# Will this change to a Trainium2 kernel pass its check?

The kernel runs 3 model parts in a row (whispe, codegen350, persimmon) on the 8 cores of one Trainium2 chip. It is written with Tile and Bass and kept as a source tree under src/, which a build step joins into one file. The check builds it, runs it in the instruction-level simulator with the race detector on, and compares the outputs with a reference. The source before the change passes.

## The change

~~~diff
--- a/src/codegen350/setup.py
+++ b/src/codegen350/setup.py
@@ -6,14 +6,14 @@
 class State:
     pass
 def load_small(env, const):
-    st, small = State(), env.nc.scalar
+    st = State()
     w = lambda n: env.ins["codegen350_" + n]
     sec = env.stream.section("codegen_small")
-    st.rows, st.spans = load_rows(const, sec, {k: w(k) for k in ("g_a", "b_a", "b_up", "b_down")}, "c", small)
+    st.rows, st.spans = load_rows(const, sec, {k: w(k) for k in ("g_a", "b_a", "b_up", "b_down")}, "c", None)
     st.tables = {}
     for n in ("cos", "sin"):
         st.tables[n] = const.tile([P, C.TT, C.ROTATED // 2], BF16, name=f"{n}_rows")
-        sec.add(st.tables[n], st.tables[n][:], w(n).rearrange("(t p) j -> p t j", p=P), small)
+        sec.add(st.tables[n], st.tables[n][:], w(n).rearrange("(t p) j -> p t j", p=P), None)
     sec.issue()
     return st
 def load(env, st):
--- a/src/common/consts.py
+++ b/src/common/consts.py
@@ -15,7 +15,7 @@
         self.minus_half = pool.tile([P, 4], F32, name="minus_half")
         nc.vector.memset(self.minus_half[:], -0.5)
     def warm(self, env, n, bank=7):
-        ps = env.arena.bank(bank, [P, 512], F32, "warm")
+        ps = env.arena.bank(bank, [P, 512], F32, "warm") if n else None
         for _ in range(n):
             env.nc.tensor.matmul(ps[:], self.zeros[:, :P], self.zeros[:], start=True, stop=True)
 def make_pair_swap(env, pool, ident, heads, head_dim, rotated):
--- a/src/common/softmax.py
+++ b/src/common/softmax.py
@@ -28,7 +28,7 @@
     def divide(self, u):
         nc = self.env.nc
         nc.vector.reciprocal(u.inv[:], u.total[:])
-        nc.gpsimd.tensor_scalar(u.p[:], u.p[:], u.inv[:], 1.0, op0=ALU.mult, op1=ALU.mult)
+        nc.vector.tensor_scalar(u.p[:], u.p[:], u.inv[:], None, op0=ALU.mult)
     def turn(self, u):
         nc = self.env.nc
         turned = self.turns.take([P, u.tiles, P], BF16)
@@ -43,11 +43,12 @@
     def mix(self, u):
         for rt in range(u.tiles):
             self.env.nc.tensor.matmul(u.out()[u.e, :], u.v[:, rt, u.e], u.pt[:, rt, :], start=rt == 0, stop=rt == u.tiles - 1)
-    def run(self, units, after):
+    def run(self, units, after, warm=None):
         n = len(units)
         for i in range(-2, n + 1):
             if i + 2 < n:
                 self.score(units[i + 2])
+            self.env.consts.warm(self.env, (warm or {}).get(i, 0))
             if 0 <= i + 1 < n:
                 self.exp(units[i + 1])
             if 0 <= i < n:
--- a/src/persimmon/finish.py
+++ b/src/persimmon/finish.py
@@ -17,7 +17,7 @@
 def finish(env, st, tt, bank):
     nc, box = env.nc, env.exchange.inbox
     ps = env.arena.bank(bank, [P, C.COLS], F32, "p_sum")
-    total(env, ps[:], box.parts[2 - tt], env.consts.ident)
+    total(env, ps[:], box.parts[1 + tt], env.consts.ident)
     nc.vector.tensor_tensor(st.y2[:, tt, :], ps[:], st.resid[:, tt, :], op=ALU.add)
     whole = box.h[tt][:].rearrange("p r k i -> p r (k i)")
     out = env.outs[2][tt * P : (tt + 1) * P, :].rearrange("p (r c) -> p r c", r=RANKS)
--- a/src/persimmon/mlp.py
+++ b/src/persimmon/mlp.py
@@ -8,7 +8,7 @@
         pos = ring.take([P, C.TOKENS], F32)
         env.nc.scalar.activation(pos[:], ps, ACT.Relu, bias=st.b_up[:, t : t + 1])
         env.nc.vector.tensor_tensor(st.hid[:, t, :], pos[:], pos[:], op=ALU.mult)
-    return hidden(env, Banks(env.arena, (0, 1, 2, 3), "p_up"), st.w_up[:, : C.KH, :], lambda kt: env.exchange.inbox.h[2][:, :, kt, :], C.HT, square_relu)
+    return hidden(env, Banks(env.arena, (4, 5, 6), "p_up"), st.w_up[:, : C.KH, :], lambda kt: env.exchange.inbox.h[2][:, :, kt, :], C.HT, square_relu)
 def down(env, st, tt):
     nc, x = env.nc, env.exchange
     banks = Banks(env.arena, (4, 5, 0, 1), "p_dn")
@@ -23,5 +23,5 @@
         else:
             nc.vector.tensor_copy(dst, src)
         yield
-    x.scatter(x.inbox.parts[2 - tt][:], part[:].rearrange("p s c -> p (s c)"))
+    x.scatter(x.inbox.parts[1 + tt][:], part[:].rearrange("p s c -> p (s c)"))
 
--- a/src/persimmon/setup.py
+++ b/src/persimmon/setup.py
@@ -5,11 +5,11 @@
 class State:
     pass
 def load_small(env, const):
-    st, small = State(), env.nc.scalar
+    st = State()
     w = lambda n: env.ins["persimmon_" + n]
     sec = env.stream.section("persimmon_small")
-    st.rows, st.spans = load_rows(const, sec, {k: w(k) for k in ("g_m", "b_m", "b_up")}, "p", small)
-    st.b_down_row = load_row(const, sec, w("b_down"), "p_b_down_row", small)
+    st.rows, st.spans = load_rows(const, sec, {k: w(k) for k in ("g_m", "b_m", "b_up")}, "p", None)
+    st.b_down_row = load_row(const, sec, w("b_down"), "p_b_down_row", None)
     sec.issue()
     return st
 def load(env, st):
--- a/src/schedule.py
+++ b/src/schedule.py
@@ -26,23 +26,22 @@
     w_setup.place(env, w)
     with env.tc.manual_schedule():
         env.consts.warm(env, 26)
-        w_setup.turn(env, w, const)
-        c_setup.turn(env, c, const, pool)
-        p_setup.turn(env, p, const)
-        att = whispe_front(env, pool, w)
+        att = whispe_front(env, const, pool, w)
         w_setup.place_hidden(env, w)
         whispe_attention(env, const, pool, w, att)
-        whispe_mlp(env, const, pool, w, c)
+        whispe_mlp(env, const, pool, w, c, p)
         codegen(env, const, pool, w, c, p)
         persimmon(env, p, c)
 def part(env, n):
     return env.arena.place(f"part{n % 2}", [P, RANKS, 256], BF16)
-def whispe_front(env, pool, w):
+def whispe_front(env, const, pool, w):
     norm, project = w_norm.NormIn(env, w, pool), w_qkv.Project(env, w)
     for tt in range(3):
         norm.moments(tt)
     for third in range(3):
         norm.turn(third)
+        if third == 0:
+            w_setup.turn(env, w, const)
         norm.affine(third)
         for tt in range(2 * third + 3, min(6, 2 * third + 5)):
             norm.moments(tt)
@@ -64,38 +63,53 @@
     merge = w_merge.merge(env, w, pool, 0)
     play(merge, att, merge, att, merge)
     drain(att)
-def whispe_mlp(env, const, pool, w, c):
-    weave(chain(w_mlp.up(env, w, 1), w_mlp.down(env, w, 1, part(env, 0))), w_merge.merge(env, w, pool, 2), first=2)
+def whispe_mlp(env, const, pool, w, c, p):
+    weave(chain(w_mlp.up(env, w, 1), w_mlp.down(env, w, 1, part(env, 0))), w_merge.merge(env, w, pool, 2), first=1)
+    c_setup.turn(env, c, const, pool)
     c_setup.place(env, c)
     fold = c_setup.fold(env, c, const)
-    weave(w_mlp.up(env, w, 0), fold)
-    box = {}
-    to_codegen = lambda b, bank: chain(lambda: box.update(s=w_mlp.finish(env, w, b, bank)), lambda: c_norm.norm_in(env, c, pool, w.y0, b, box["s"]))
-    weave(chain(w_mlp.down(env, w, 0, part(env, 1)), w_mlp.up(env, w, 2)), to_codegen(1, 6))
+    play(fold)
+    weave(w_mlp.up(env, w, 0), chain(fold))
+    norm = codegen_norm(env, pool, w, c, 1, 6)
+    play((norm, 2))
+    weave(w_mlp.down(env, w, 0, part(env, 1)), norm)
+    p_setup.turn(env, p, const)
+    weave(w_mlp.up(env, w, 2), fold)
     drain(fold)
-    weave(w_mlp.down(env, w, 2, part(env, 0)), to_codegen(0, 7))
+def codegen_norm(env, pool, w, c, b, bank):
+    sums = w_mlp.finish(env, w, b, bank)
+    yield
+    yield from c_norm.norm_in(env, c, pool, w.y0, b, sums)
 def codegen(env, const, pool, w, c, p):
     project = c_qkv.Project(env, c, pool)
-    drain(project.run(1), project.queries(1), c_mlp.up(env, c, 1), project.run(0))
+    fold = p_setup.fold(env, p, const)
+    norm = codegen_norm(env, pool, w, c, 0, 7)
+    play((norm, 2))
+    weave(chain(project.run(1), project.queries(1)), norm)
+    weave(c_mlp.up(env, c, 1), fold)
+    drain(project.run(0))
     down = [c_mlp.Down(env, c, b, part(env, b)) for b in (0, 1)]
     weave(c_attention.attention(env, c, pool, 1), down[1].mlp())
     drain(down[1].attention())
-    w_mlp.finish(env, w, 2, 7)
-    weave(chain(project.queries(0), c_mlp.up(env, c, 0)), p_setup.fold(env, p, const))
-    weave(c_attention.attention(env, c, pool, 0), down[0].mlp())
-    sums = c_mlp.finish(env, c, 1, 1)
+    weave(w_mlp.down(env, w, 2, part(env, 0)), fold)
+    sums = c_mlp.finish(env, c, 1, 7)
     p_setup.place(env, p)
     y1 = c.y1[:, :, 32:64]
-    drain(p_norm.norm_in(env, p, pool, y1, sums))
+    weave(p_norm.norm_in(env, p, pool, y1, sums), project.queries(0))
     p_finish.send_residual(env, p, y1)
+    drain(fold, c_mlp.up(env, c, 0))
+    w_mlp.finish(env, w, 2, 6)
+    att = c_attention.attention(env, c, pool, 0)
+    play((att, 2))
+    weave(p_mlp.up(env, p), att)
     w_mlp.rows_out(env, w, 0)
-    drain(down[0].attention())
+    drain(down[0].mlp(), down[0].attention())
 def persimmon(env, p, c):
-    drain(p_mlp.up(env, p))
+    p_finish.residual(env, p, 6)
+    drain(p_mlp.down(env, p, 0))
     c_mlp.finish(env, c, 0, 6)
     c_mlp.rows_out(env, c, 7)
-    p_finish.residual(env, p, 6)
-    drain(p_mlp.down(env, p, 0), p_mlp.down(env, p, 1))
+    drain(p_mlp.down(env, p, 1))
     p_finish.finish(env, p, 0, 2)
     p_finish.finish(env, p, 1, 3)
 
--- a/src/whispe/attention.py
+++ b/src/whispe/attention.py
@@ -22,5 +22,5 @@
             nc.vector.tensor_scalar(out, src, st.cols.col("b_v"), None, op0=ALU.add)
             if first:
                 env.exchange.scatter(env.exchange.inbox.mix[b][:], st.mix[b][:].rearrange("p s i -> p (s i)"))
-    return pipe.run(units, after)
+    return pipe.run(units, after, {-1: 4, 0: 5, 1: 2, 2: 2, 3: 1, 4: 1})
 
--- a/src/whispe/setup.py
+++ b/src/whispe/setup.py
@@ -16,11 +16,11 @@
     st.g_a, st.b_a = (const.tile([P, C.KT], BF16, name=f"w_{n}") for n in ("g_a", "b_a"))
     for n in ("g_a", "b_a"):
         sec.add(getattr(st, n), getattr(st, n)[:], w(n).rearrange("(p t) -> p t", t=C.KT), nc.scalar)
-    st.rows, st.spans = load_rows(const, sec, {k: w(k) for k in ("b_q", "b_k", "b_v", "g_m", "b_m", "b_up", "b_o", "b_down")}, "w", nc.scalar)
     for n in ("w_k", "w_q", "w_v"):
         t = a.place(f"w.{n}", [P, C.KT, P], BF16)
         sec.add(t, t[:], w(n).rearrange("(p t) n -> p t n", t=C.KT))
         setattr(st, n, t)
+    st.rows, st.spans = load_rows(const, sec, {k: w(k) for k in ("b_q", "b_k", "b_v", "g_m", "b_m", "b_up", "b_o", "b_down")}, "w", None)
     st.own = a.place("w.own", [C.OWN, C.DIM], BF16)
     own = [bass.ds(env.rank * C.BLOCK + b * C.BLOCK * RANKS, C.BLOCK) for b in range(C.BLOCKS)]
     sec.group(st.own, [(st.own[b * C.BLOCK : (b + 1) * C.BLOCK, :], w("x")[own[b], :]) for b in range(C.BLOCKS)])
~~~

## Review

The diff reorders almost every stage in src/schedule.py, swaps persimmon parts indices and moves persimmon's up projection to banks 4, 5 and 6. Starting from the hunk in src/schedule.py: what order does the unchanged schedule use around those calls?

~~~text
$ cat -n src/schedule.py | sed -n '1,80p'
1	from src.codegen350 import attention as c_attention
2	from src.codegen350 import mlp as c_mlp
3	from src.codegen350 import norm_in as c_norm
4	from src.codegen350 import qkv as c_qkv
5	from src.codegen350 import setup as c_setup
6	from src.common.env import BF16, P, RANKS
7	from src.common.exchange import Exchange
8	from src.common.order import chain, drain, play, weave
9	from src.common.stream import Stream
10	from src.persimmon import finish as p_finish
11	from src.persimmon import mlp as p_mlp
12	from src.persimmon import norm_in as p_norm
13	from src.persimmon import setup as p_setup
14	from src.whispe import attention as w_attention
15	from src.whispe import merge as w_merge
16	from src.whispe import mlp as w_mlp
17	from src.whispe import norm_in as w_norm
18	from src.whispe import qkv as w_qkv
19	from src.whispe import setup as w_setup
20	def run(env, stack, const, pool):
21	    env.stream = Stream(env)
22	    w, c, p = w_setup.load(env, const), c_setup.load_small(env, const), p_setup.load_small(env, const)
23	    c_setup.load(env, c)
24	    p_setup.load(env, p)
25	    env.exchange = Exchange(env, stack, 24)
26	    w_setup.place(env, w)
27	    with env.tc.manual_schedule():
28	        env.consts.warm(env, 26)
29	        w_setup.turn(env, w, const)
30	        c_setup.turn(env, c, const, pool)
31	        p_setup.turn(env, p, const)
32	        att = whispe_front(env, pool, w)
33	        w_setup.place_hidden(env, w)
34	        whispe_attention(env, const, pool, w, att)
35	        whispe_mlp(env, const, pool, w, c)
36	        codegen(env, const, pool, w, c, p)
37	        persimmon(env, p, c)
38	def part(env, n):
39	    return env.arena.place(f"part{n % 2}", [P, RANKS, 256], BF16)
40	def whispe_front(env, pool, w):
41	    norm, project = w_norm.NormIn(env, w, pool), w_qkv.Project(env, w)
42	    for tt in range(3):
43	        norm.moments(tt)
44	    for third in range(3):
45	        norm.turn(third)
46	        norm.affine(third)
47	        for tt in range(2 * third + 3, min(6, 2 * third + 5)):
48	            norm.moments(tt)
49	        project.turned("k", third)
50	        if third < 2:
51	            project.turned("q", third)
52	            project.values(third)
53	    att = w_attention.attention(env, w, pool, (1, 0, 2))
54	    play(att)
55	    project.values(2)
56	    project.turned("q", 2)
57	    w_merge.turn_input(env, w)
58	    return att
59	def whispe_attention(env, const, pool, w, att):
60	    fold = w_setup.fold(env, w, const)
61	    play((att, 2), fold, att, (fold, 2), att, (fold, 2), att, (fold, 2), att, (fold, 2), att)
62	    merge = w_merge.merge(env, w, pool, 1)
63	    play(att, merge, att, merge, att, merge, (att, 2))
64	    merge = w_merge.merge(env, w, pool, 0)
65	    play(merge, att, merge, att, merge)
66	    drain(att)
67	def whispe_mlp(env, const, pool, w, c):
68	    weave(chain(w_mlp.up(env, w, 1), w_mlp.down(env, w, 1, part(env, 0))), w_merge.merge(env, w, pool, 2), first=2)
69	    c_setup.place(env, c)
70	    fold = c_setup.fold(env, c, const)
71	    weave(w_mlp.up(env, w, 0), fold)
72	    box = {}
73	    to_codegen = lambda b, bank: chain(lambda: box.update(s=w_mlp.finish(env, w, b, bank)), lambda: c_norm.norm_in(env, c, pool, w.y0, b, box["s"]))
74	    weave(chain(w_mlp.down(env, w, 0, part(env, 1)), w_mlp.up(env, w, 2)), to_codegen(1, 6))
75	    drain(fold)
76	    weave(w_mlp.down(env, w, 2, part(env, 0)), to_codegen(0, 7))
77	def codegen(env, const, pool, w, c, p):
78	    project = c_qkv.Project(env, c, pool)
79	    drain(project.run(1), project.queries(1), c_mlp.up(env, c, 1), project.run(0))
80	    down = [c_mlp.Down(env, c, b, part(env, b)) for b in (0, 1)]
~~~

The old order runs the three whispe up projections and both codegen norms inside whispe_mlp, with part(env, 1) placed before part(env, 0) is reused. Hazards opened: inbox parts counts once scatters are reordered, reuse of part0 and part1 while a scatter reads them, banks 4 to 7 shared between woven generators, and arena placement. The import of Exchange points here: how do src/common/exchange.py scatters and receives order and count?

~~~text
$ cat -n src/common/exchange.py | sed -n '1,80p'
1	from concourse import mybir
2	from concourse.libnrt import PhysicalAddress, get_dma_mask_from_physical, logical_to_physical_core_id
3	from src.common.env import BF16, P, RANKS
4	GROUPS = [list(range(RANKS))]
5	class Inbox:
6	    def __init__(self, env):
7	        a, nc = env.arena, env.nc
8	        self.mix = [a.place(f"in.mix{b}", [P, RANKS, 32], BF16) for b in range(3)]
9	        self.h = [a.place(f"in.h{b}", [P, RANKS, 8, 32], BF16) for b in range(3)]
10	        self.parts = [a.place(f"in.parts{b}", [P, RANKS, 256], BF16) for b in range(3)]
11	        self.cols = a.place("in.cols", [P, RANKS, 2, 32], BF16)
12	        self.y0 = nc.dram_tensor("y0_all", [768, 1024], BF16)
13	        self.y1 = nc.dram_tensor("y1_all", [512, 1024], BF16)
14	    def all(self):
15	        return [*self.mix, *self.h, *self.parts, self.cols, self.y0, self.y1]
16	class Exchange:
17	    def __init__(self, env, stack, sems):
18	        self.env, self.inbox, self.used = env, Inbox(env), 0
19	        self.cc = stack.enter_context(env.tc.collective(replica_groups=GROUPS, shared_outs=[t[:] for t in self.inbox.all()], sems=sems))
20	    def _slot(self):
21	        self.used += 1
22	        return self.cc.sems[self.used - 1]
23	    def gather(self, every, mine):
24	        slot = self._slot()
25	        inc = self.cc.remote_dma_broadcast_einops(every, mine, remote_sem=slot, repeat="R p f -> S p R f")
26	        self.cc.wait_inc(slot, inc, acquire=[every])
27	    def scatter(self, every, mine):
28	        slot = self._slot()
29	        inc = self.cc.remote_dma_broadcast_einops(every, mine, remote_sem=slot, rearrange="R p (S f) -> S p R f")
30	        self.cc.wait_inc(slot, inc, acquire=[every])
31	    def to_zero(self, whole, slot_of, mine, store):
32	        sem = self._slot()
33	        for arm in self.arms(mybir.EngineType.Pool):
34	            rank = arm.logical % RANKS
35	            me, zero = (logical_to_physical_core_id(x, arm.node_id_4, trn_type="TRN2") for x in (arm.logical, arm.logical - rank))
36	            to = PhysicalAddress.from_phys(zero)
37	            self.cc.remote_dma(slot_of(rank), mine, remote_sem=sem, pid=to.pnc, routing_id=to.rid, dma_engine_mask=get_dma_mask_from_physical(me, zero))
38	            if rank == 0:
39	                self.cc.wait_inc(sem, arrivals(), acquire=[whole])
40	        for arm in self.arms(mybir.EngineType.SP):
41	            if arm.logical % RANKS == 0:
42	                store()
43	    def arms(self, engine):
44	        return self.env.tc.SwitchCoreId([engine], n=256)
45	def arrivals():
46	    phys = [logical_to_physical_core_id(x, 0, trn_type="TRN2") for x in range(RANKS)]
47	    return sum(bin(get_dma_mask_from_physical(p, phys[0])).count("1") for p in phys)
~~~

src/common/exchange.py lines 20-30 give each gather or scatter its own slot, so counts do not mix between them; but lines 8-13 hold three parts buffers reused by peers, which a remote write may overwrite. The parts swap in the diff makes that decisive: which src lines write or read inbox buffers?

~~~text
$ grep -rnE '\.scatter\(|\.gather\(|to_zero\(|box\.(parts|h|cols|mix|y0|y1)' src
src/common/exchange.py:31:    def to_zero(self, whole, slot_of, mine, store):
src/whispe/mlp.py:8:    return hidden(env, Banks(env.arena, banks, "w_up"), st.w_up, lambda kt: env.exchange.inbox.h[b][:, :, kt, :], C.HT, gelu)
src/whispe/mlp.py:12:    env.exchange.scatter(env.exchange.inbox.parts[b][:], part[:].rearrange("p s f -> p (s f)"))
src/whispe/mlp.py:16:    total(env, ps.rearrange("p k i -> p (k i)"), env.exchange.inbox.parts[b], env.consts.ident)
src/whispe/mlp.py:20:    nc, y0 = env.nc, env.exchange.inbox.y0
src/whispe/mlp.py:27:    env.exchange.to_zero(y0[:, :], lambda r: by_core[r], rows[:], lambda: nc.sync.dma_start(env.outs[0][:, :], y0[:, :]))
src/whispe/merge.py:16:            nc.tensor.matmul(y[:, ct, :], st.w_o[:, r, ct * P : (ct + 1) * P], box.mix[b][:, r, :], start=r == 0, stop=r == C.KT - 1)
src/whispe/merge.py:21:    env.exchange.gather(box.h[b][:].rearrange("p r k i -> p r (k i)"), st.h2_own[b][:].rearrange("p k i -> p (k i)"))
src/whispe/attention.py:24:                env.exchange.scatter(env.exchange.inbox.mix[b][:], st.mix[b][:].rearrange("p s i -> p (s i)"))
src/persimmon/norm_in.py:5:    env.exchange.gather(env.exchange.inbox.h[2][:].rearrange("p r k i -> p r (k i)"), st.xn_own[:].rearrange("p k i -> p (k i)"))
src/persimmon/mlp.py:11:    return hidden(env, Banks(env.arena, (0, 1, 2, 3), "p_up"), st.w_up[:, : C.KH, :], lambda kt: env.exchange.inbox.h[2][:, :, kt, :], C.HT, square_relu)
src/persimmon/mlp.py:26:    x.scatter(x.inbox.parts[2 - tt][:], part[:].rearrange("p s c -> p (s c)"))
src/persimmon/finish.py:7:    env.exchange.scatter(env.exchange.inbox.cols[:].rearrange("p r k i -> p r (k i)"), st.twice[:].rearrange("p h k i -> p (h k i)"))
src/persimmon/finish.py:10:    nc.gpsimd.tensor_copy(st.x_flat[:].rearrange("p k (r i) -> p k r i", i=C.BLOCK), env.exchange.inbox.cols[:].rearrange("p r k i -> p k r i"))
src/persimmon/finish.py:20:    total(env, ps[:], box.parts[2 - tt], env.consts.ident)
src/persimmon/finish.py:22:    whole = box.h[tt][:].rearrange("p r k i -> p r (k i)")
src/persimmon/finish.py:24:    env.exchange.to_zero(box.h[tt][:], lambda r: whole[:, r, :], st.y2[:, tt, :], lambda: nc.sync.dma_start(out, whole))
src/codegen350/norm_in.py:7:    env.exchange.gather(env.exchange.inbox.h[b][:].rearrange("p r k i -> p r (k i)"), st.h_own[:, b, :, :].rearrange("p k i -> p (k i)"))
src/codegen350/mlp.py:10:    return hidden(env, Banks(env.arena, (0, 1), "c_up"), st.w_up, lambda kt: env.exchange.inbox.h[b][:, :, kt, :], C.HT, gelu)
src/codegen350/mlp.py:21:        x.scatter(x.inbox.parts[self.b][:], self.part[:].rearrange("p s f -> p (s f)"))
src/codegen350/mlp.py:24:    total(env, ps.rearrange("p k i -> p (k i)"), env.exchange.inbox.parts[b], env.consts.ident)
src/codegen350/mlp.py:28:    nc, y1 = env.nc, env.exchange.inbox.y1
src/codegen350/mlp.py:35:    env.exchange.to_zero(y1[:, :], lambda r: by_core[r], rows[:], lambda: nc.sync.dma_start(env.outs[1][:, :], y1[:, :]))
src/codegen350/qkv.py:12:            nc.tensor.matmul(ps[:], st.w_kqv[:, kt, n * P : (n + 1) * P], self.env.exchange.inbox.h[b][:, :, kt, :], start=kt == 0, stop=kt == C.KT - 1)
~~~

The diff changes the calls around p_setup.place and moves the part(env, 0) call of whispe block 2 in src/schedule.py, so SBUF sharing matters too: where are arena offsets set in src?

~~~text
$ grep -rnE '"part0"|part0|in\.parts|"w\.own"|def place|def bank|in\.h|c\.y1' src
src/schedule.py:88:    y1 = c.y1[:, :, 32:64]
src/common/arena.py:17:_IN = _row(_end(_W3), *[(f"in.mix{b}", 512) for b in BLOCKS], *[(f"in.h{b}", 4096) for b in BLOCKS], *[(f"in.parts{b}", 4096) for b in BLOCKS], ("in.cols", 1024))
src/common/arena.py:21:              *[(f"c.p{i}", 1024) for i in range(2)], *[(f"c.pt{i}", 1024) for i in range(2)], ("c.y1", 1024))
src/common/arena.py:22:_PART = _row(_FRONT["w.h"][0], ("part0", 4096), ("part1", 4096), ("w.rows", 2048), ("c.rows", 2048))
src/common/arena.py:23:_BACK = _row(_end(_FRONT), *[(f"w.mix{b}", 512) for b in BLOCKS], ("w.x1", 3072), *[(f"w.h2_own{b}", 512) for b in BLOCKS], ("w.y0", 1536), ("w.own", 2048))
src/common/arena.py:30:    def place(self, name, shape, dtype):
src/common/arena.py:37:    def bank(self, first, shape, dtype, name):
src/common/stream.py:13:    def place(self, name, dram):
src/common/exchange.py:9:        self.h = [a.place(f"in.h{b}", [P, RANKS, 8, 32], BF16) for b in range(3)]
src/common/exchange.py:10:        self.parts = [a.place(f"in.parts{b}", [P, RANKS, 256], BF16) for b in range(3)]
src/whispe/setup.py:24:    st.own = a.place("w.own", [C.OWN, C.DIM], BF16)
src/whispe/setup.py:31:def place(env, st):
src/whispe/setup.py:40:def place_hidden(env, st):
src/persimmon/setup.py:31:def place(env, st):
src/build.py:181:    def place(name):
src/codegen350/setup.py:56:def place(env, st):
src/codegen350/setup.py:63:    st.y1 = a.place("c.y1", [P, C.KT, C.OWN], BF16)
~~~

The list is complete: parts[1] is filled by whispe 1, codegen 1 and now persimmon 0; parts[2] by whispe 2 and persimmon 1. src/common/arena.py lines 17-23 lay tiles on a fixed map, and w.own, c.y1 and part0 appear there. Which tiles overlap in bytes, and how does bank hand out PSUM?

~~~text
$ cat -n src/common/arena.py | sed -n '1,62p'
1	from concourse import mybir
2	BANK, FLOAT32 = 2048, mybir.dt.float32
3	BLOCKS = range(3)
4	def _row(base, *items):
5	    out = {}
6	    for name, size in items:
7	        out[name] = (base, size)
8	        base += size
9	    return out
10	def _end(row):
11	    return max(a + n for a, n in row.values())
12	_W1 = _row(0, ("w.w_k", 2048), ("w.w_q", 2048), ("w.w_v", 2048), ("w.w_o", 16384), ("w.w_up", 8192), ("w.w_down", 8192))
13	_W2 = _row(_end(_W1), ("c.w_kqv", 6144), ("c.w_o", 2048), ("c.w_up", 8192), ("c.w_down", 8192))
14	_W3 = _row(_end(_W2), ("p.w_up", 32768), ("p.w_down", 32768))
15	_HID = _row(0, *[(f"w.hid{b}", 2048) for b in BLOCKS])
16	_P_ACT = _row(_W1["w.w_o"][0], ("p.hid", 4096), ("p.resid", 2048), ("p.xn_own", 512), ("p.twice", 1024))
17	_IN = _row(_end(_W3), *[(f"in.mix{b}", 512) for b in BLOCKS], *[(f"in.h{b}", 4096) for b in BLOCKS], *[(f"in.parts{b}", 4096) for b in BLOCKS], ("in.cols", 1024))
18	_FRONT = _row(_end(_IN), *[(f"w.x{t}", 2048) for t in range(6)], ("w.q", 1536), ("w.k", 1536), ("w.v", 1536), ("w.h", 12288))
19	_SOFT = _row(_end(_IN), *[(f"w.p{i}", 1536) for i in BLOCKS], *[(f"w.pt{i}", 1536) for i in BLOCKS])
20	_C_ACT = _row(_end(_IN), ("c.h_own", 1024), ("c.resid", 2048), ("c.q", 1024), ("c.k", 1024), ("c.v", 1024), ("c.mix", 1024), ("c.hid", 4096),
21	              *[(f"c.p{i}", 1024) for i in range(2)], *[(f"c.pt{i}", 1024) for i in range(2)], ("c.y1", 1024))
22	_PART = _row(_FRONT["w.h"][0], ("part0", 4096), ("part1", 4096), ("w.rows", 2048), ("c.rows", 2048))
23	_BACK = _row(_end(_FRONT), *[(f"w.mix{b}", 512) for b in BLOCKS], ("w.x1", 3072), *[(f"w.h2_own{b}", 512) for b in BLOCKS], ("w.y0", 1536), ("w.own", 2048))
24	_P_BACK = _row(_end(_FRONT), ("p.x_flat", 1024), ("p.y2", 1024), ("p.pos0", 1024), ("p.pos1", 1024))
25	PLAN = {**_W1, **_W2, **_W3, **_HID, **_P_ACT, **_IN, **_FRONT, **_SOFT, **_C_ACT, **_PART, **_BACK, **_P_BACK}
26	class Arena:
27	    def __init__(self, env, stack):
28	        self.sbuf = stack.enter_context(env.tc.tile_pool(name="arena", bufs=1))
29	        self.psum = stack.enter_context(env.tc.psum_pool(name="banks", bufs=1))
30	    def place(self, name, shape, dtype):
31	        at, size = PLAN[name]
32	        n = {"bfloat16": 2, "float32": 4}[dtype.name]
33	        for d in shape[1:]:
34	            n *= d
35	        assert n <= size, (name, n, size)
36	        return self.sbuf.tile(list(shape), dtype, name=name.replace(".", "_"), offset=at)
37	    def bank(self, first, shape, dtype, name):
38	        return self.psum.tile(list(shape), dtype, name=name, tag=f"bank{first}_{name}", offset=first * BANK)
39	    def norm_bank(self, first, name):
40	        both = self.bank(first, [128, 320], FLOAT32, name)
41	        return both[:, :256].rearrange("p (k i) -> p k i", k=8), both[:, 256:].rearrange("p (j i) -> p j i", j=2)
42	class Banks:
43	    def __init__(self, arena, firsts, name):
44	        self.arena, self.firsts, self.name, self.n = arena, firsts, name, 0
45	    def take(self, shape, dtype):
46	        first = self.firsts[self.n % len(self.firsts)]
47	        self.n += 1
48	        return self.arena.bank(first, shape, dtype, self.name)
49	class Ring:
50	    def __init__(self, arena, names):
51	        self.arena, self.names, self.n = arena, names, 0
52	    def take(self, shape, dtype):
53	        self.n += 1
54	        return self.arena.place(self.names[(self.n - 1) % len(self.names)], shape, dtype)
~~~

src/codegen350/mlp.py lines 10-35 appeared in the list of inbox users, where Down and finish read part and parts. Which banks do Down.mlp, Down.attention and finish use?

~~~text
$ cat -n src/codegen350/mlp.py | sed -n '1,36p'
1	from src.common.arena import Banks
2	from src.common.env import ACT, ALU, BF16, P, RANKS
3	from src.common.mlp import Partial, hidden, total
4	from src.codegen350 import config as C
5	def _cols(b):
6	    return slice(b * C.SPAN, (b + 1) * C.SPAN)
7	def up(env, st, b):
8	    def gelu(t, ps):
9	        env.nc.scalar.activation(st.hid[:, t, _cols(b)], ps, ACT.Gelu_apprx_tanh, bias=st.bias[:, 3 + t : 4 + t])
10	    return hidden(env, Banks(env.arena, (0, 1), "c_up"), st.w_up, lambda kt: env.exchange.inbox.h[b][:, :, kt, :], C.HT, gelu)
11	class Down:
12	    def __init__(self, env, st, b, part):
13	        self.env, self.st, self.b, self.part = env, st, b, part
14	        self.sum = Partial(env, Banks(env.arena, (4, 5, 6, 7), "c_dn"), part, C.KT, ("dve", "act"))
15	    def mlp(self):
16	        st = self.st
17	        return self.sum.add([(st.w_down[:, ht, :], st.hid[:, ht, _cols(self.b)]) for ht in range(C.HT)], True, False)
18	    def attention(self):
19	        st, x = self.st, self.env.exchange
20	        yield from self.sum.add([(st.w_o[:, 0, :], st.mix[:, _cols(self.b)])], False, True)
21	        x.scatter(x.inbox.parts[self.b][:], self.part[:].rearrange("p s f -> p (s f)"))
22	def finish(env, st, b, bank):
23	    ps, sums = env.arena.norm_bank(bank, "c_sum")
24	    total(env, ps.rearrange("p k i -> p (k i)"), env.exchange.inbox.parts[b], env.consts.ident)
25	    env.nc.vector.tensor_tensor(st.y1[:, :, b * C.BLOCK : (b + 1) * C.BLOCK], ps, st.resid[:, b, :, :], op=ALU.add)
26	    return sums
27	def rows_out(env, st, bank):
28	    nc, y1 = env.nc, env.exchange.inbox.y1
29	    ps = env.arena.bank(bank, [C.OWN, C.DIM], BF16, "c_rows")
30	    for kt in range(C.KT):
31	        nc.tensor.transpose(ps[:, kt * P : (kt + 1) * P], st.y1[:, kt, :], env.consts.ident[:])
32	    rows = env.arena.place("c.rows", [C.OWN, C.DIM], BF16)
33	    nc.scalar.copy(rows[:], ps[:])
34	    by_core = y1[:, :].rearrange("(b r i) n -> r b i n", r=RANKS, i=C.BLOCK)
35	    env.exchange.to_zero(y1[:, :], lambda r: by_core[r], rows[:], lambda: nc.sync.dma_start(env.outs[1][:, :], y1[:, :]))
~~~

src/common/arena.py lines 18-24 show two conflicts: p.x_flat, p.y2 and the pos tiles lie over w.mix and w.x1, while w_mlp.finish for block 2 now follows p_setup.place; and part(env, 0) for whispe block 2 is now placed after codegen took part0. Who places and uses those tiles?

~~~text
$ grep -rnE '\.place\(|x1\b|x_flat|y2\b|Ring\(|resid|Partial|self\.part\b|\.own\b' src
src/schedule.py:26:    w_setup.place(env, w)
src/schedule.py:39:    return env.arena.place(f"part{n % 2}", [P, RANKS, 256], BF16)
src/schedule.py:69:    c_setup.place(env, c)
src/schedule.py:87:    p_setup.place(env, p)
src/schedule.py:90:    p_finish.send_residual(env, p, y1)
src/schedule.py:97:    p_finish.residual(env, p, 6)
src/common/arena.py:16:_P_ACT = _row(_W1["w.w_o"][0], ("p.hid", 4096), ("p.resid", 2048), ("p.xn_own", 512), ("p.twice", 1024))
src/common/arena.py:20:_C_ACT = _row(_end(_IN), ("c.h_own", 1024), ("c.resid", 2048), ("c.q", 1024), ("c.k", 1024), ("c.v", 1024), ("c.mix", 1024), ("c.hid", 4096),
src/common/arena.py:23:_BACK = _row(_end(_FRONT), *[(f"w.mix{b}", 512) for b in BLOCKS], ("w.x1", 3072), *[(f"w.h2_own{b}", 512) for b in BLOCKS], ("w.y0", 1536), ("w.own", 2048))
src/common/arena.py:24:_P_BACK = _row(_end(_FRONT), ("p.x_flat", 1024), ("p.y2", 1024), ("p.pos0", 1024), ("p.pos1", 1024))
src/common/arena.py:54:        return self.arena.place(self.names[(self.n - 1) % len(self.names)], shape, dtype)
src/common/stream.py:15:        return self.env.arena.place(name, [P, k // P, n], BF16)
src/common/stream.py:24:        tile = self.stream.place(name, dram)
src/common/mlp.py:12:class Partial:
src/common/mlp.py:14:        self.env, self.part, self.tiles, self.engines = env, part, tiles, engines
src/common/mlp.py:31:        dst = self.part[:, :, 2 * pair * BLOCK : (2 * pair + 2) * BLOCK].rearrange("p s (j i) -> p j s i", j=2)
src/common/exchange.py:8:        self.mix = [a.place(f"in.mix{b}", [P, RANKS, 32], BF16) for b in range(3)]
src/common/exchange.py:9:        self.h = [a.place(f"in.h{b}", [P, RANKS, 8, 32], BF16) for b in range(3)]
src/common/exchange.py:10:        self.parts = [a.place(f"in.parts{b}", [P, RANKS, 256], BF16) for b in range(3)]
src/common/exchange.py:11:        self.cols = a.place("in.cols", [P, RANKS, 2, 32], BF16)
src/whispe/mlp.py:3:from src.common.mlp import Partial, hidden, total
src/whispe/mlp.py:11:    yield from Partial(env, Banks(env.arena, banks, "w_dn"), part, C.KT, ("dve", "act")).add(terms, True, True)
src/whispe/mlp.py:17:    env.nc.vector.tensor_tensor(st.y0[:, :, own], ps, st.x1[:, :, own], op=ALU.add)
src/whispe/mlp.py:24:    rows = env.arena.place("w.rows", [C.OWN, C.DIM], BF16)
src/whispe/setup.py:13:    st.x = [a.place(f"w.x{tt}", [P, C.DIM], BF16) for tt in range(C.TT)]
src/whispe/setup.py:21:        t = a.place(f"w.{n}", [P, C.KT, P], BF16)
src/whispe/setup.py:24:    st.own = a.place("w.own", [C.OWN, C.DIM], BF16)
src/whispe/setup.py:26:    sec.group(st.own, [(st.own[b * C.BLOCK : (b + 1) * C.BLOCK, :], w("x")[own[b], :]) for b in range(C.BLOCKS)])
src/whispe/setup.py:33:    st.h = a.place("w.h", [P, C.KT, C.TOKENS], BF16)
src/whispe/setup.py:34:    st.q, st.k = (a.place(f"w.{n}", [P, C.TOKENS], BF16) for n in "qk")
src/whispe/setup.py:35:    st.v = a.place("w.v", [P, C.TT, P], BF16)
src/whispe/setup.py:36:    st.mix = [a.place(f"w.mix{b}", [P, RANKS, C.BLOCK], BF16) for b in blocks]
src/whispe/setup.py:37:    st.x1 = a.place("w.x1", [P, C.KT, C.OWN], F32)
src/whispe/setup.py:38:    st.h2_own = [a.place(f"w.h2_own{b}", [P, C.KT, C.BLOCK], BF16) for b in blocks]
src/whispe/setup.py:39:    st.y0 = a.place("w.y0", [P, C.KT, C.OWN], BF16)
src/whispe/setup.py:41:    st.hid = [env.arena.place(f"w.hid{b}", [P, C.HT, C.SPAN], BF16) for b in range(C.BLOCKS)]
src/whispe/merge.py:8:        nc.tensor.transpose(ps[:, kt, :], st.own[:, kt * P : (kt + 1) * P], env.consts.ident[: C.OWN, : C.OWN])
src/whispe/merge.py:9:    nc.vector.tensor_tensor(st.x1[:], ps[:], st.cols.col("b_o").unsqueeze(2).broadcast_to([P, C.KT, C.OWN]), op=ALU.add)
src/whispe/merge.py:18:    nc.vector.tensor_tensor(near[:], y, st.x1[:, :, own], op=ALU.add)
src/whispe/merge.py:19:    nc.vector.tensor_tensor(st.x1[:, :, own], y, st.x1[:, :, own], op=ALU.add)
(77 lines in all)
~~~

src/common/arena.py line 36 passes an explicit offset to a pool tile. Which lines of the library decide what happens when a new tile is placed over an older one that still has later accesses?

~~~text
$ grep -rnE 'offset.*overlap|overlap.*(tile|release)|released|use.after|def release|manual_schedule|stale' lib/concourse
(library or docs, not printed)
~~~

src/whispe/mlp.py line 17 reads st.x1 in finish, and the codegen part0 clash stands. Which page or line under docs says what a later placement over an older tile waits for, and when the older one counts as released?

~~~text
$ grep -rnE 'overlap|[Rr]eleased|last (use|access|reader)|explicit offset|offset=|[Dd]eadlock|slot' docs
(library or docs, not printed)
~~~

The printed part of the search for .place( shows no file of persimmon, although src/schedule.py line 87 calls p_setup.place and its new position precedes w_mlp.finish for block 2. Which tiles does src/persimmon/setup.py place there, and do x_flat and y2 belong to them?

~~~text
$ cat -n src/persimmon/setup.py | sed -n '1,45p'
1	from src.common.env import ALU, BF16, F32, P
2	from src.common.fold import fold_bias, fold_twice
3	from src.common.vectors import load_row, load_rows, spread_row, turn_rows
4	from src.persimmon import config as C
5	class State:
6	    pass
7	def load_small(env, const):
8	    st, small = State(), env.nc.scalar
9	    w = lambda n: env.ins["persimmon_" + n]
10	    sec = env.stream.section("persimmon_small")
11	    st.rows, st.spans = load_rows(const, sec, {k: w(k) for k in ("g_m", "b_m", "b_up")}, "p", small)
12	    st.b_down_row = load_row(const, sec, w("b_down"), "p_b_down_row", small)
13	    sec.issue()
14	    return st
15	def load(env, st):
16	    w = lambda n: env.ins["persimmon_" + n]
17	    sec = env.stream.section("persimmon")
18	    for n in ("w_up", "w_down"):
19	        setattr(st, n, sec.weight(f"p.{n}", w(n), 8))
20	    sec.issue(depth=3)
21	def turn(env, st, const):
22	    st.cols = turn_rows(env, const, env.arena.bank(7, [P, 128], BF16, "cols"), st.rows, st.spans, "p")
23	    st.b_down = spread_row(env, const, env.arena.bank(7, [P, C.COLS], F32, "spread")[:], st.b_down_row, "p_b_down")
24	def fold(env, st, const):
25	    ps = env.arena.bank(7, [P, C.HT], F32, "fold")
26	    fold_bias(env, ps, st.w_up, st.cols.exact("b_m"))
27	    st.b_up = const.tile([P, C.HT], F32, name="p_b_up")
28	    env.nc.vector.tensor_tensor(st.b_up[:], ps[:], st.cols.col("b_up"), op=ALU.add)
29	    yield
30	    yield from fold_twice(env, st.w_up, st.cols.col("g_m"))
31	def place(env, st):
32	    a = env.arena
33	    st.hid = a.place("p.hid", [P, C.HT, C.TOKENS], BF16)
34	    st.resid = a.place("p.resid", [P, C.TT, C.COLS], F32)
35	    st.xn_own = a.place("p.xn_own", [P, C.KH, C.BLOCK], BF16)
36	    st.twice = a.place("p.twice", [P, 2, C.KH, C.BLOCK], BF16)
37	    st.x_flat = a.place("p.x_flat", [P, 2, C.TOKENS], BF16)
38	    st.y2 = a.place("p.y2", [P, C.TT, C.COLS], BF16)
~~~

p_setup.place takes x_flat and y2 at src/persimmon/setup.py lines 37-38; y2 spans bytes 1024 to 2048 of its row and w.x1 starts at 1536, so they share 512 bytes. docs/SKILL.md lines 167-169 point to the programming-models page 02-tile.md. What rule does it give for tiles at an explicit offset?

~~~text
$ grep -rnE 'offset=|same bytes|manual_schedule|first write waits|Deadlock detected|after it was|older tile|earlier tile' docs/programming-models/02-tile.md
grep: docs/programming-models/02-tile.md: No such file or directory
~~~

The last search gave no answer: the page is not at the path it named. The rule decides both whether whispe block 2 can take part0 over codegen part0 and whether w.x1 can be read after y2. Which lines under docs or its subfolders speak of a tile with offset and of use after a newer overlapping tile?

~~~text
$ grep -rnE '.{0,300}(\.tile\([^)]*offset=|`offset=|[Oo]verlapping tile|shares? bytes|same bytes|other bytes).{0,500}' docs
(library or docs, not printed)
~~~

docs/trainium-docs/programming-models/02-tile.md line 48, cut off in print, says that hand-placed tiles may overlap and that the first write to a tile is held back until the last use of those tiles that were written earlier on the same bytes; placement alone therefore likely does no harm. That settles part0 and w.x1 as likely safe. Bank use inside qkv, norm and attention code was not read and stays open. Does the changed kernel pass the check?

## Verdict

1. The change reorders codegen and persimmon stages, swaps persimmon parts buffers, adds warm matmuls on bank 7 and moves small loads to other queues.
2. Codegen part0 is placed before whispe block 2 takes part0, but both stages of down[0] run only in the new last line of codegen, after the whispe scatter. Line 48 of 02-tile.md orders by first write, so this likely holds.
3. p.y2 (1024 to 2048) and the pos tiles (2048 to 4096) lie over w.x1 (1536 to 4608) in arena.py lines 23-24. The last read of w.x1, whispe/mlp.py line 17 for block 2, now stands before persimmon up and before y2 is written in finish.
4. parts[1] goes whispe 1, codegen 1, persimmon 0; the gather of h[2] needs codegen finish 1 on each core first. parts[2] goes whispe 2, persimmon 1; the codegen 0 scatter, sent after whispe finish 2 and awaited by codegen finish 0, stands between. Each transfer has its own slot (exchange.py lines 20-30).
5. Open, unread: whether Project.run and queries touch bank 7 while the norms hold it, whether warm or whispe turn meets a live bank 7 tile, and whether weave finishes both generators. A bank 7 conflict is the heaviest risk and would likely be a deadlock. The old weaves have no later drain for merge or norm, so weave likely finishes both. The kernel likely passes.

Forecast: passes.

## The check

~~~text
tile_stack_whispe_codegen350_persimmon.py: 32 modules, 1088 lines
Relative error of output 0 in the simulator: 3.471e-03
Relative error of output 1 in the simulator: 5.085e-03
Relative error of output 2 in the simulator: 5.965e-03
1 passed
~~~

## What the pass rests on

The check answered that the changed kernel passes. The parts choice of persimmon carries a cross-core order, because w_mlp.finish for block 2 reads parts[2] after the persimmon gather. Starting from the p_mlp hunk: how does down at src/persimmon/mlp.py choose its parts buffer and tile?

~~~text
$ cat -n src/persimmon/mlp.py | sed -n '1,27p'
1	from src.common.arena import Banks, Ring
2	from src.common.env import ACT, ALU, BF16, F32, P, RANKS
3	from src.common.mlp import hidden
4	from src.persimmon import config as C
5	def up(env, st):
6	    ring = Ring(env.arena, ("p.pos0", "p.pos1"))
7	    def square_relu(t, ps):
8	        pos = ring.take([P, C.TOKENS], F32)
9	        env.nc.scalar.activation(pos[:], ps, ACT.Relu, bias=st.b_up[:, t : t + 1])
10	        env.nc.vector.tensor_tensor(st.hid[:, t, :], pos[:], pos[:], op=ALU.mult)
11	    return hidden(env, Banks(env.arena, (4, 5, 6), "p_up"), st.w_up[:, : C.KH, :], lambda kt: env.exchange.inbox.h[2][:, :, kt, :], C.HT, square_relu)
12	def down(env, st, tt):
13	    nc, x = env.nc, env.exchange
14	    banks = Banks(env.arena, (4, 5, 0, 1), "p_dn")
15	    part = env.arena.place(f"part{tt}", [P, RANKS, C.COLS], BF16)
16	    for c in range(4):
17	        ps = banks.take([P, 512], F32)
18	        for ht in range(C.HT):
19	            nc.tensor.matmul(ps[:], st.hid[:, ht, tt * P : (tt + 1) * P], st.w_down[:, ht, c * 512 : (c + 1) * 512], start=ht == 0, stop=ht == C.HT - 1)
20	        dst, src = part[:, 2 * c : 2 * c + 2, :], ps[:].rearrange("p (s c) -> p s c", s=2)
21	        if c % 2:
22	            nc.scalar.copy(dst, src)
23	        else:
24	            nc.vector.tensor_copy(dst, src)
25	        yield
26	    x.scatter(x.inbox.parts[1 + tt][:], part[:].rearrange("p s c -> p (s c)"))
~~~

The order on which the parts choice rests is in the new codegen and persimmon functions. In src/schedule.py as changed, what stands between w_mlp.finish for block 2 and each persimmon down?

~~~text
$ cat -n src/schedule.py | sed -n '82,115p'
82	    yield from c_norm.norm_in(env, c, pool, w.y0, b, sums)
83	def codegen(env, const, pool, w, c, p):
84	    project = c_qkv.Project(env, c, pool)
85	    fold = p_setup.fold(env, p, const)
86	    norm = codegen_norm(env, pool, w, c, 0, 7)
87	    play((norm, 2))
88	    weave(chain(project.run(1), project.queries(1)), norm)
89	    weave(c_mlp.up(env, c, 1), fold)
90	    drain(project.run(0))
91	    down = [c_mlp.Down(env, c, b, part(env, b)) for b in (0, 1)]
92	    weave(c_attention.attention(env, c, pool, 1), down[1].mlp())
93	    drain(down[1].attention())
94	    weave(w_mlp.down(env, w, 2, part(env, 0)), fold)
95	    sums = c_mlp.finish(env, c, 1, 7)
96	    p_setup.place(env, p)
97	    y1 = c.y1[:, :, 32:64]
98	    weave(p_norm.norm_in(env, p, pool, y1, sums), project.queries(0))
99	    p_finish.send_residual(env, p, y1)
100	    drain(fold, c_mlp.up(env, c, 0))
101	    w_mlp.finish(env, w, 2, 6)
102	    att = c_attention.attention(env, c, pool, 0)
103	    play((att, 2))
104	    weave(p_mlp.up(env, p), att)
105	    w_mlp.rows_out(env, w, 0)
106	    drain(down[0].mlp(), down[0].attention())
107	def persimmon(env, p, c):
108	    p_finish.residual(env, p, 6)
109	    drain(p_mlp.down(env, p, 0))
110	    c_mlp.finish(env, c, 0, 6)
111	    c_mlp.rows_out(env, c, 7)
112	    drain(p_mlp.down(env, p, 1))
113	    p_finish.finish(env, p, 0, 2)
114	    p_finish.finish(env, p, 1, 3)
~~~

src/schedule.py line 109 runs persimmon down 0 before line 110, codegen finish 0, which reads parts[0]; line 112 runs down 1 after it. With block 0 on parts[2] nothing printed orders a peer's scatter after line 101. Does the wait_inc docstring in lib/concourse/tile.py make a later remote transfer wait for earlier arrivals?

~~~text
$ grep -rnE 'def wait_inc|acquire=|also wait|later remote|arrivals' lib/concourse/tile.py
(library or docs, not printed)
~~~

The search pointed to lib/concourse/tile.py lines 727-774. Does the full docstring order a later transfer of the same core, and thus a peer's write, behind the parts[0] arrivals?

~~~text
$ cat -n lib/concourse/tile.py | sed -n '727,780p'
(library or docs, not printed)
~~~

The docstring in lib/concourse/tile.py says that the marker of wait_inc executes nothing unless block_collective is set or the semaphore is a kept one; src/common/exchange.py uses neither, so the marker is no Pool wait. An order can still come from a data dependence or an engine order, such as codegen finish 0. Does exchanging the two persimmon parts buffers alone, in down and finish, leave a peer's write into parts[2] unordered with the whispe read?

Persimmon down 0 uses parts[1], last read by codegen finish 1, whose result feeds the h[2] gather that every peer needs. Whispe finish 2, which reads parts[2], stands after that gather in the schedule. Down 1 writes parts[2] safely, since codegen finish 0 before it waits for parts[0], sent by each core after whispe finish 2. With the buffers exchanged, down 0 of a fast peer writes parts[2] with no such wait, and the write should race with the TensorE read in whispe finish 2 on another core.

~~~diff
--- a/src/persimmon/finish.py
+++ b/src/persimmon/finish.py
@@ -17,7 +17,7 @@
 def finish(env, st, tt, bank):
     nc, box = env.nc, env.exchange.inbox
     ps = env.arena.bank(bank, [P, C.COLS], F32, "p_sum")
-    total(env, ps[:], box.parts[1 + tt], env.consts.ident)
+    total(env, ps[:], box.parts[2 - tt], env.consts.ident)
     nc.vector.tensor_tensor(st.y2[:, tt, :], ps[:], st.resid[:, tt, :], op=ALU.add)
     whole = box.h[tt][:].rearrange("p r k i -> p r (k i)")
     out = env.outs[2][tt * P : (tt + 1) * P, :].rearrange("p (r c) -> p r c", r=RANKS)
--- a/src/persimmon/mlp.py
+++ b/src/persimmon/mlp.py
@@ -23,5 +23,5 @@
         else:
             nc.vector.tensor_copy(dst, src)
         yield
-    x.scatter(x.inbox.parts[1 + tt][:], part[:].rearrange("p s c -> p (s c)"))
+    x.scatter(x.inbox.parts[2 - tt][:], part[:].rearrange("p s c -> p (s c)"))
 
~~~

The build should succeed, and the simulator's race detector should report a RaceCondition on parts[2] between a peer's remote write from persimmon down 0 and the matmul read of whispe finish for block 2.

~~~text
tile_stack_whispe_codegen350_persimmon.py: 32 modules, 1088 lines
E   concourse.bass_interp.WorkerRaceCondition: Worker process crashed during simulation: 2 (exit code 1), 3 (exit code 1), 4 (exit code 1), 5 (exit code 1), 6 (exit code 1), 7 (exit code 1), 8 (exit code 1)
E   Worker 2 raised bass_rust.RaceCondition: Multi-core race on in_parts2_284: prior op issued by core 1, current op issued by core 7 (detected on core 1)
E   WRITE(in_parts2_284) without proper synchronization with prior op READ(in_parts2_284) which is core 1 PE instruction #2594, but this WRITE is only synchronized with core 1 PE instructions through #2514.
E   Prior Instruction I-2341 :  PE Matmult out=[dt.float32@w_sum_2333_set:[[320, 128], [1, 256]]] in=[dt.bfloat16@in_parts2_284_set+1792:[[2048, 128], [1, 256]], dt.bfloat16@ident_113_set:[[128, 128], [1, 128]]] start_tensor_calc=False stop_tensor_calc=True tile_size=(128, 128) tile_position=(0, 0) ldweights=False  update:S[PE_88]+=8 layer=timed_kernel
E   Current Instruction I-2941 :  PL RemoteDMABroadcastHostgenTriggerAnt wait:S[Activation_88]>=114 out=[dt.bfloat16@in_parts2_284_set:[[2048, 128], [1, 2048]]] in=[dt.bfloat16@part0_2900_set:[[2048, 128], [1, 2048]]] contiguous_bytes=512 remote_sem=143 remote_sem_name=collective_16_88 local_sem_update=SyncUpdate(sync_type='semaphore', id=156, ant_name='DMAHOSTGEN1_88', update_mode='sem-add-imm', update_value=16, update_reg=None) src_stride_d=512 src_stride_i=262144 src_stride_j=0 dst_stride_s=512 dst_stride_i=262144 dst_stride_j=0 dim_i=128 dim_j=1 dst_shared=False cce=0 cce_dtype=0 replica_group_size=8 port_peer_only=False  layer=timed_kernel
E   Prior READ AP: PhysicalAccessPattern(ap=[[2048, 128], [1, 256]], offset=1792, dtype=dt.bfloat16, dynamic_ap_info=None, memref='in_parts2_284', memsetref='in_parts2_284_set', shape_register=None, bass_ap=None)
E   Current WRITE AP: PhysicalAccessPattern(ap=[[2048, 128], [1, 256]], offset=1792, dtype=dt.bfloat16, dynamic_ap_info=None, memref='in_parts2_284', memsetref='in_parts2_284_set', shape_register=None, bass_ap=None)
E   Shadow view of prior READ:1363
E   Shadow view of current WRITE:1363
E   Prior Instruction Traceback:
E     File "test_sim_stack_whispe_codegen350_persimmon.py", line 1161, in test_tile_stack_whispe_codegen350_persimmon
E       _rtest()
E     File "test_sim_stack_whispe_codegen350_persimmon.py", line 867, in test_tile_stack_whispe_codegen350_persimmon
E       _ret = tile_stack_whispe_codegen350_persimmon_kernel(tc, ins, outs)
E     File "src/main.py:19, in tile_stack_whispe_codegen350_persimmon_kernel
E       schedule__run(env, stack, const, pool)
E     File "src/schedule.py:33, in schedule__run
E       schedule__codegen(env, const, pool, w, c, p)
E     File "src/schedule.py:101, in schedule__codegen
E       whispe_mlp__finish(env, w, 2, 6)
E     File "src/whispe/mlp.py:16, in whispe_mlp__finish
E       common_mlp__total(env, ps.rearrange("p k i -> p (k i)"), env.exchange.inbox.parts[b], env.consts.ident)
E     File "src/common/mlp.py:39, in common_mlp__total
E       env.nc.tensor.matmul(ps, ident[:], parts[:, r, :], start=r == 0, stop=r == 7)
E   Current Instruction Traceback:
E     File "test_sim_stack_whispe_codegen350_persimmon.py", line 1161, in test_tile_stack_whispe_codegen350_persimmon
E       _rtest()
E     File "test_sim_stack_whispe_codegen350_persimmon.py", line 867, in test_tile_stack_whispe_codegen350_persimmon
E       _ret = tile_stack_whispe_codegen350_persimmon_kernel(tc, ins, outs)
E     File "src/main.py:19, in tile_stack_whispe_codegen350_persimmon_kernel
E       schedule__run(env, stack, const, pool)
E     File "src/schedule.py:34, in schedule__run
E       schedule__persimmon(env, p, c)
E     File "src/schedule.py:109, in schedule__persimmon
E       common_order__drain(persimmon_mlp__down(env, p, 0))
E     File "src/common/order.py:11, in common_order__drain
E       for _ in stage:
E     File "src/persimmon/mlp.py:26, in persimmon_mlp__down
E       x.scatter(x.inbox.parts[2 - tt][:], part[:].rearrange("p s c -> p (s c)"))
E     File "src/common/exchange.py:29, in scatter
...
E       trigger = self.tc.nc.gpsimd.remote_dma_broadcast_einops(
E     File "concourse/bass.py", line 830, in remote_dma_broadcast_einops
E   (The other workers' errors are in this exception's `raised`, and on stderr.)
1 failed
~~~

## Why

The changed schedule moves whispe finish 2, which reads parts[2], behind persimmon's gather into h[2]. Persimmon down 0 now scatters into parts[1], last read by codegen finish 1, whose result feeds that gather. Down 1 scatters into parts[2] after codegen finish 0 has read parts[0], which each core sends after whispe finish 2. Restoring only parts[2 - tt] in src/persimmon/mlp.py and src/persimmon/finish.py gave a RaceCondition: core 7's write from down 0 against core 1's PE read from src/schedule.py line 101. The run bears out the buffer choice under this order; it does not isolate codegen finish 0 as down 1's guard, nor test the bank changes. In these sources, reuse of parts[2] held where each core's last read preceded a send that the writing peer awaited, and raced where no such send stood between.

Read before the verdict: src/schedule.py:1-80, src/common/exchange.py:1-80, src/common/arena.py:1-62, src/codegen350/mlp.py:1-36, src/persimmon/setup.py:1-45.
